# Will this change to a Trainium2 kernel pass its check?

The kernel runs 3 model parts in a row (wavlm, owsm, tinymoe) on the 8 cores of one Trainium2 chip. It is written with Tile and Bass and kept as a source tree under src/, which a build step joins into one file. The check builds it, runs it in the instruction-level simulator with the race detector on, and compares the outputs with a reference. The source before the change passes.

## The change

~~~diff
--- a/src/owsm/load.py
+++ b/src/owsm/load.py
@@ -57,8 +57,9 @@
     load_bias(cx, t)
 def load_wo(cx, t):
     cx.stream.rows(t, WO, cx.ins["owsm_w_o"][:, :])
-def load_wout(cx, t):
-    cx.stream.rows(t, WOUT, cx.ins["owsm_w_out"][:, :])
+def load_wout(cx, t, half):
+    rows = KT * P
+    cx.stream.rows(t, WOUT[2 * half : 2 * half + 2], cx.ins["owsm_w_out"][rows * half : rows * (half + 1), :])
 def load_merge(cx, t, branch):
     at = cx.nc.sync.snap(cx.pid % 2 * (HALF * P) + branch * KT * P)
     cx.stream.rows(t, [MERGE[branch]], cx.ins["owsm_w_merge"][bass.ds(at, HALF * P), :])
--- a/src/owsm/plan.py
+++ b/src/owsm/plan.py
@@ -36,7 +36,6 @@
     book = Book("attn", attn_start)
     t.put(book, **{n: ([P, KT // 2, D // 2], BF) for n in WO + WOUT})
     t.put(book, **{n: ([P, HALF, D], BF) for n in MERGE})
-    t.put(Book("attn", 8 * 1024), toep32=([32, HEADS, SPAN + 96], BF))
     book = Book("ffn")
     t.put(book, **{n: ([P, KT // 2, HID // 2], BF) for n in UP})
     t.put(book, **{n: ([P, KT // 2, D], BF) for n in DOWN})
@@ -53,7 +52,7 @@
     )
     keep("norm_x", NormTiles(t, book, "nx", KT, OWN))
     t.put(book, y1=([OWN, D], BF))
-    t.put(Book("own", 2 * HALF * MERGE_TAPS * P * 2), stat=([1, 2, TOK], F32))
+    t.put(Book("own", 2 * HALF * MERGE_TAPS * P * 2), stat=([1, 2, TOK], F32), toep32=([32, HEADS, SPAN + 96], BF))
     book = Book("work", work_start)
     t.put(
         book,
--- a/src/schedule.py
+++ b/src/schedule.py
@@ -65,6 +65,8 @@
     w_load.load_rows(cx, w)
     o_load.load_vectors(cx, o)
     t_load.load_vectors(cx, t)
+    o_load.load_first(cx, o)
+    o_load.load_qkv(cx, o)
     o_prep.clear(cx, o)
     w_load.turn_tokens(cx, w)
     w.pack.turn(7)
@@ -78,8 +80,7 @@
     w_load.turn_own(cx, w)
     warm(cx, 7, 13)
     cx.stream.after(w_attend.take_mix(cx, w))
-    o_load.load_first(cx, o)
-    o_load.load_wo(cx, o)
+    w_load.load_down(cx, w)
     one, zero = w_out.out_proj(cx, w, 1, 3, 4, 6), w_out.out_proj(cx, w, 0, 1, 2)
     step(one, 3)
     warm(cx, 6, 1)
@@ -103,8 +104,8 @@
     finish(o_prep.prepare(cx, o), t_load.tables(cx, t))
     step(ups)
     cx.stream.after(cx.last_mm)
-    o_load.load_qkv(cx, o)
-    t_load.load_past(cx, t, "keys")
+    o_load.load_wo(cx, o)
+    o_load.load_wout(cx, o, 0)
     finish(ups)
     f1.activate(1)
     f0.activate(0)
@@ -117,7 +118,8 @@
     last = w_ffn.last_norm(cx, w, 1, f1, 0)
     step(last)
     cx.stream.after(cx.last_mm)
-    o_load.load_wout(cx, o)
+    o_load.load_wout(cx, o, 1)
+    t_load.load_past(cx, t, "keys")
     weave(last, downs)
     weave(o_hand.take_over(cx, o, w.y0T[:, :, W_OWN + PART :], 0), downs)
     finish(downs)
--- a/src/wavlm/load.py
+++ b/src/wavlm/load.py
@@ -53,8 +53,9 @@
     ins, s = cx.ins, cx.stream
     wo = ins["wavlm_w_o"][:, :].rearrange("(j r) n -> r j n", r=W)
     s.load([t.wo2[:], t.wo1[:]], [(t.wo2[:], wo[0:P]), (t.wo1[0:64], wo[P:W, 0:2]), (t.wo1[64:P], wo[P:W, 2:4])])
-    s.rows(t, UP, ins["wavlm_w_up"][:, :], cut=1)
-    s.rows(t, DOWN, ins["wavlm_w_down"][:, :])
+    s.rows(t, UP, ins["wavlm_w_up"][:, :])
+def load_down(cx, t):
+    cx.stream.rows(t, DOWN, cx.ins["wavlm_w_down"][:, :])
 def turn_tokens(cx, t):
     for i in range(QT):
         ps = cx.arena.bank(i, "w_xT_ps", BF)
~~~

## Review

Nothing has been printed yet besides the change, which moves load_first, load_qkv, load_wo, load_wout and load_past in src/schedule.py and shifts toep32 to another book in src/owsm/plan.py. What does src/owsm/plan.py place in which book, and at what offsets?

~~~text
$ cat -n src/owsm/plan.py | sed -n '1,80p'
1	from src.common.arena import Book, Plan
2	from src.common.hw import BF, CORES, F32, P
3	from src.common.norm import NormTiles
4	from src.common.pack import Pack
5	from src.owsm.config import D, HALF, HEADS, HID, KT, MERGE_TAPS, OWN, PAD, QT, SEEN, SPAN, TAPS, TOK, WIDE
6	WO = ["wo0", "wo1"]
7	WOUT = ["wout0", "wout1", "wout2", "wout3"]
8	MERGE = ["merge0", "merge1"]
9	UP = ["up0", "up1"]
10	DOWN = ["down0", "down1"]
11	def make_plan(cx, swap_start, attn_start, work_start):
12	    t = Plan(cx.arena, "o_")
13	    keep = t.__dict__.__setitem__
14	    book = Book("mid")
15	    t.put(
16	        book,
17	        wqkv=([P, KT, 3 * P], BF),
18	        win=([P, KT, 4 * P], BF),
19	        toep=([P, HEADS, SPAN], BF),
20	        xmine=([P, SEEN, OWN], BF),
21	        q0=([P, TOK], BF),
22	        q1=([P, TOK], BF),
23	        k=([P, TOK], BF),
24	        vT=([P, TOK], BF),
25	        v=([P, QT, P], BF),
26	        gate=([P, 2, TOK + 2], BF),
27	        val=([P, 2, TOK], BF),
28	        dev=([P, 2, TOK], BF),
29	        root=([P, TOK], F32),
30	        norm=([P, 2, TOK + 2 * PAD], BF),
31	        diag=([P, 2, TAPS, P], BF),
32	        parts=([P, 3, TOK + 2], BF),
33	    )
34	    t.put(book, **{f"prob{i}": ([P, TOK], BF) for i in range(3)})
35	    t.put(book, **{f"probT{i}": ([P, QT, P], BF) for i in range(3)})
36	    book = Book("attn", attn_start)
37	    t.put(book, **{n: ([P, KT // 2, D // 2], BF) for n in WO + WOUT})
38	    t.put(book, **{n: ([P, HALF, D], BF) for n in MERGE})
39	    t.put(Book("attn", 8 * 1024), toep32=([32, HEADS, SPAN + 96], BF))
40	    book = Book("ffn")
41	    t.put(book, **{n: ([P, KT // 2, HID // 2], BF) for n in UP})
42	    t.put(book, **{n: ([P, KT // 2, D], BF) for n in DOWN})
43	    book = Book("own")
44	    t.put(
45	        book,
46	        mdiag=([P, 2 * HALF, MERGE_TAPS, P], BF),
47	        part=([P, KT, OWN], BF),
48	        x2=([P, KT, OWN], BF),
49	        h=([P, KT, OWN], BF),
50	        hid=([P, KT, 2, OWN], BF),
51	        fpart=([P, KT, OWN], BF),
52	        y1T=([P, KT, OWN], BF),
53	    )
54	    keep("norm_x", NormTiles(t, book, "nx", KT, OWN))
55	    t.put(book, y1=([OWN, D], BF))
56	    t.put(Book("own", 2 * HALF * MERGE_TAPS * P * 2), stat=([1, 2, TOK], F32))
57	    book = Book("work", work_start)
58	    t.put(
59	        book,
60	        sendm=([P, CORES, 2, WIDE], BF),
61	        sendg=([P, CORES, 2, 2, WIDE], BF),
62	        pair=([P, 2 * HALF, 2, WIDE], BF),
63	        m=([P, 2 * HALF, 2, OWN], BF),
64	    )
65	    book = Book("swap", swap_start)
66	    t.put(
67	        book,
68	        xh=([P, CORES, SEEN, OWN], BF),
69	        stats=([CORES, 2, TOK], F32),
70	        mixes=([P, CORES, 2, WIDE], BF),
71	        gateds=([P, CORES, 2, 2, WIDE], BF),
72	        back=([P, KT, OWN], BF),
73	        hpeer=([P, KT, OWN], BF),
74	        fback=([P, KT, OWN], BF),
75	    )
76	    keep("swap_end", book.at)
77	    book = cx.const_book
78	    t.put(
79	        book,
80	        bias=([P, 7], F32),
~~~

src/owsm/plan.py showed six WO and WOUT tiles first in book attn from attn_start, toep32 at attn byte 8192 before the change, and stat in own after mdiag, where toep32 follows it now. In src/schedule.py, in which order do the loads and the phases run up to line 109?

~~~text
$ cat -n src/schedule.py | sed -n '30,109p'
30	from src.wavlm.config import D as W_D
31	from src.wavlm.config import OWN as W_OWN
32	from src.wavlm.config import PART
33	from src.wavlm.plan import make_plan as w_plan
34	ORDERED = {getattr(mybir.EngineType, e) for e in ("PE", "Activation", "DVE", "SP")}
35	TRANSFERS = ["w_mix", "w_ffn1_x", "w_ffn1_y", "w_ffn0_x", "w_ffn0_y", "w_y1", "w_y0"]
36	TRANSFERS += ["o_x", "o_stats", "o_mix", "o_gated0", "o_gated1", "o_merge", "o_ffn_x", "o_ffn_y", "o_y1", "t_x", "t_parts"]
37	def run(tc, ins, outs):
38	    with tc.manual_schedule(engines=ORDERED):
39	        cx = Ctx(tc, ins, outs)
40	        w = w_plan(cx)
41	        o = o_plan(cx, w.swap_end, w.after_out, w.after_y0)
42	        t = t_plan(cx, o.swap_end)
43	        open_exchange(cx, w, o, t)
44	        f0 = wavlm(cx, w, o, t)
45	        owsm(cx, w, o, t, f0)
46	        tinymoe(cx, w, o, t, f0)
47	    cx.close()
48	def open_exchange(cx, w, o, t):
49	    dram = cx.nc.dram_tensor
50	    y0 = [dram(f"y0_block{b}", [CORES - 1, W_OWN, W_D], BF) for b in range(2)]
51	    w.__dict__["y0_all"] = [y[:, :, :] for y in y0]
52	    o.__dict__["y1_all"] = dram("y1_rows", [CORES - 1, O_OWN, O_D], BF)[:, :, :]
53	    cx.nc.gpsimd.memset(t.parts[:], 0.0)
54	    tiles = [w.got, w.peer0, w.peer1, w.back0, w.back1, o.xh, o.stats, o.mixes, o.gateds, o.back, o.hpeer, o.fback, t.hroot, t.parts]
55	    cx.exchange = Exchange(cx, [x[:] for x in tiles] + w.y0_all + [o.y1_all], TRANSFERS)
56	def wavlm(cx, w, o, t):
57	    warm(cx, 7, 15)
58	    w_load.clear(cx, w)
59	    w_load.load_inputs(cx, w)
60	    w_load.load_vectors(cx, w)
61	    use(cx, "exp")
62	    w_load.spread_bias(cx, w)
63	    w_load.load_own(cx, w)
64	    w_load.load_weights(cx, w)
65	    w_load.load_rows(cx, w)
66	    o_load.load_vectors(cx, o)
67	    t_load.load_vectors(cx, t)
68	    o_prep.clear(cx, o)
69	    w_load.turn_tokens(cx, w)
70	    w.pack.turn(7)
71	    w_qkv.two_heads(cx, w)
72	    w_qkv.third_head(cx, w)
73	    attention = w_attend.attend(cx, w)
74	    step(attention)
75	    w_qkv.values(cx, w)
76	    finish(attention)
77	    w_attend.send_mix(cx, w)
78	    w_load.turn_own(cx, w)
79	    warm(cx, 7, 13)
80	    cx.stream.after(w_attend.take_mix(cx, w))
81	    o_load.load_first(cx, o)
82	    o_load.load_wo(cx, o)
83	    one, zero = w_out.out_proj(cx, w, 1, 3, 4, 6), w_out.out_proj(cx, w, 0, 1, 2)
84	    step(one, 3)
85	    warm(cx, 6, 1)
86	    step(one)
87	    step(zero)
88	    step(one)
89	    step(zero)
90	    warm(cx, 6, 4)
91	    finish(one)
92	    f1 = w_ffn.make_ffn(cx, w, 1, ((0, 5), (6, 7)), (4, 3))
93	    f1.give_tokens()
94	    finish(f1.ups(0), zero)
95	    use(cx, "gelu")
96	    f1.activate(0)
97	    f0 = w_ffn.make_ffn(cx, w, 0, ((1, 2), (6, 7)), (2, 3))
98	    f0.give_tokens()
99	    ups = f1.ups(1)
100	    finish(f0.ups(0))
101	    for bank, pack in zip((3, 4, 5), (o.vec, o.tapvec, t.vec)):
102	        pack.turn(bank)
103	    finish(o_prep.prepare(cx, o), t_load.tables(cx, t))
104	    step(ups)
105	    cx.stream.after(cx.last_mm)
106	    o_load.load_qkv(cx, o)
107	    t_load.load_past(cx, t, "keys")
108	    finish(ups)
109	    f1.activate(1)
~~~

Lines 56 to 109 of src/schedule.py gave the order up to f1.activate(1): load_first and load_wo follow stream.after(take_mix) at line 80, load_qkv follows stream.after(cx.last_mm) at line 105. What order follows from line 109, and where do load_wout and load_merge stand?

~~~text
$ cat -n src/schedule.py | sed -n '109,188p'
109	    f1.activate(1)
110	    f0.activate(0)
111	    finish(f1.downs(1))
112	    f1.give_sums()
113	    finish(f1.downs(0), f0.ups(1))
114	    f0.activate(1)
115	    use(cx, "exp")
116	    downs = f0.downs(1, each=18)
117	    last = w_ffn.last_norm(cx, w, 1, f1, 0)
118	    step(last)
119	    cx.stream.after(cx.last_mm)
120	    o_load.load_wout(cx, o)
121	    weave(last, downs)
122	    weave(o_hand.take_over(cx, o, w.y0T[:, :, W_OWN + PART :], 0), downs)
123	    finish(downs)
124	    f0.give_sums()
125	    return f0
126	def owsm(cx, w, o, t, f0):
127	    own = w.y0T[:, :, W_OWN + PART :]
128	    finish(o_prep.fold_inputs(cx, o, 4), o_prep.fold_qkv(cx, o, 5), f0.downs(0))
129	    f0.park(w.parked)
130	    warm(cx, 3, 4)
131	    use(cx, "gelu")
132	    o_load.spread_bias(cx, o)
133	    inputs = o_cgmlp.inputs(cx, o, (6, 7, 0, 1))
134	    step(inputs)
135	    cx.stream.after(cx.last_mm)
136	    finish(inputs)
137	    o_load.load_merge(cx, o, 0)
138	    o_load.load_merge(cx, o, 1)
139	    o_load.load_ffn(cx, o)
140	    use(cx, "exp")
141	    o_attend.queries_keys(cx, o, (2, 3))
142	    outputs = [w_finish.turn_back(cx, w, 1, 0)]
143	    weave(o_cgmlp.local_stats(cx, o, 4), o_attend.values(cx, o, (5, 6)))
144	    finish(*outputs)
145	    attention, norm = o_attend.attend(cx, o, 5), o_cgmlp.norm_values(cx, o, (6, 7))
146	    finish(attention)
147	    o_win.send_mix(cx, o)
148	    finish(norm)
149	    gate = o_cgmlp.gate(cx, o, (6, 7))
150	    for f in range(2):
151	        step(gate)
152	        o_win.send_gated(cx, o, f)
153	    finish(o_merge.attention_branch(cx, o, 0))
154	    o_merge.smooth(cx, o, 0, 1)
155	    gated = o_merge.gated_branch(cx, o, 2)
156	    step(gated)
157	    cx.stream.after(cx.last_mm)
158	    t_load.load_weights(cx, t)
159	    finish(gated)
160	    o_merge.smooth(cx, o, 1, 3)
161	    merge = o_merge.merge(cx, o, own, (4, 5))
162	    step(merge)
163	    keys = t_load.turn_keys(cx, t, (0, 1))
164	    step(keys, 4)
165	    finish(merge)
166	    weave(o_mlp.norm(cx, o, 4), keys)
167	    use(cx, "silu")
168	    f = o_mlp.make_ffn(cx, o, ((2,), (3,)), (6, 7))
169	    f.give_tokens()
170	    finish(f.ups(0), t_load.fold(cx, t))
171	    f.activate(0)
172	    finish(f.ups(1))
173	    f.activate(1)
174	    finish(f.downs(1))
175	    f.give_sums()
176	    use(cx, "exp")
177	    finish(f.downs(0), keys)
178	    cx.nc.scalar.copy(o.y1T[:], f.finish())
179	def tinymoe(cx, w, o, t, f0):
180	    t_qkv.norm_input(cx, t, o.y1T[:, :, 0:SEQ])
181	    o_mlp.turn_back(cx, o, 6)
182	    finish(w_ffn.last_norm(cx, w, 0, f0, 3))
183	    warm(cx, 7, 3)
184	    t_qkv.project_new(cx, t)
185	    cx.stream.after(cx.last_mm)
186	    t_load.load_past(cx, t, "vals")
187	    t_load.load_out(cx, t)
188	    w_finish.store(cx, w, 1, cx.last_mm)
~~~

Lines 116 to 140 of src/schedule.py put load_wout after the stream.after at line 119, and load_merge after inputs at lines 137 and 138. In src/wavlm/plan.py, which WavLM tiles are placed in the books mid, attn, ffn and own?

~~~text
$ cat -n src/wavlm/plan.py | sed -n '1,80p'
1	from src.common.arena import Book, Plan
2	from src.common.hw import BF, F32, P
3	from src.common.norm import NormTiles
4	from src.common.pack import Pack
5	from src.wavlm.config import BLOCK, D, HEADS, HID, HT, KT, OWN, PART, QT, SPAN, TAIL, W
6	UP = [f"up{i}" for i in range(KT // 2)]
7	DOWN = [f"down{i}" for i in range(HT // 4)]
8	def make_plan(cx):
9	    t = Plan(cx.arena, "w_")
10	    book = Book("attn")
11	    t.put(
12	        book,
13	        wo2=([P, 4, D], BF),
14	        wo1=([P, 2, D], BF),
15	        own=([P, D], BF),
16	        ownT=([P, KT, 2 * OWN], BF),
17	        mixT2=([P, QT, P], BF),
18	        mixT1=([P, QT, 2, 2, PART], BF),
19	    )
20	    keep(t, "after_out", book.at)
21	    t.put(
22	        book,
23	        xT=([P, KT, BLOCK], BF),
24	        wq=([P, KT, W], BF),
25	        wk=([P, KT, W], BF),
26	        wv=([P, KT, W], BF),
27	        wqk2=([P, KT, P], BF),
28	        q0=([P, BLOCK], BF),
29	        q1=([P, BLOCK], BF),
30	        q2=([P, BLOCK], BF),
31	        k01=([P, BLOCK], BF),
32	        k2=([P, BLOCK], BF),
33	        v=([P, QT, W], BF),
34	        bv=([P, W], BF),
35	        head=([P, HEADS, BLOCK], BF),
36	        tail=([P, HEADS, SPAN], BF),
37	        send=([P, QT, W], BF),
38	    )
39	    mark = book.at
40	    t.put(book, **{f"x{i}_": ([P, D], BF) for i in range(QT)})
41	    book.at = mark
42	    t.put(book, **{f"prob{i}": ([P, BLOCK], BF) for i in range(3)})
43	    t.put(book, **{f"probT{i}": ([P, QT, P], BF) for i in range(3)})
44	    book = Book("mid")
45	    t.put(book, head32=([32, HEADS, BLOCK + 96], BF), tail32=([32, HEADS, SPAN + 6 * TAIL], BF))
46	    keep(t, "x", [t.fresh(f"x{i}_") for i in range(QT)])
47	    book = Book("ffn")
48	    t.put(book, **{name: ([P, 2, HID // 2], BF) for name in UP})
49	    t.put(book, **{name: ([P, 4, D], BF) for name in DOWN})
50	    book = Book("work")
51	    t.put(book, y0T=([P, KT, 2 * OWN], BF), y0=([OWN, 2, D], BF))
52	    keep(t, "after_y0", book.at)
53	    for b in "10":
54	        t.put(
55	            book,
56	            **{
57	                "pre" + b: ([P, KT, OWN], BF),
58	                "x" + b: ([P, KT, OWN], BF),
59	                "hid" + b: ([P, HT, 2, OWN], BF),
60	                "part" + b: ([P, KT, OWN], BF),
61	                "post" + b: ([P, KT, OWN], BF),
62	            },
63	        )
64	        keep(t, "norm" + b, NormTiles(t, book, "n" + b, KT, OWN))
65	    t.put(book, parked=([P, KT, OWN], F32))
66	    book = Book("swap")
67	    t.put(book, got=([P, QT, W], BF))
68	    for b in "01":
69	        t.put(book, **{"peer" + b: ([P, KT, OWN], BF), "back" + b: ([P, KT, OWN], BF)})
70	    keep(t, "swap_end", book.at)
71	    book = cx.const_book
72	    t.put(
73	        book,
74	        bo_rows=([KT, P], BF),
75	        bup_rows=([HT, P], BF),
76	        bdown_rows=([KT, P], BF),
77	        mx=([P, HEADS * QT], F32),
78	        sm=([P, HEADS * QT], F32),
79	    )
80	    keep(t, "pack", Pack(cx, book, "wvec", 28))
~~~

src/wavlm/plan.py lines 44 and 45 put head32 and tail32 first in mid, where wqkv and win also start, and lines 9 to 43 fill attn with the wo2 to probT tiles. In src/common/arena.py, how are books given bytes?

~~~text
$ cat -n src/common/arena.py | sed -n '1,80p'
1	from contextlib import ExitStack
2	from dataclasses import dataclass
3	from concourse import bass
4	from src.common.hw import BANK, F32, P, size_of
5	KB = 1024
6	SIZES = {
7	    "const": 10.5,
8	    "swap": 24,
9	    "attn": 54,
10	    "ffn": 36.5,
11	    "work": 21.5,
12	    "mid": 46,
13	    "own": 15,
14	}
15	REGIONS, _at = {}, 0
16	for _name, _kb in SIZES.items():
17	    REGIONS[_name] = (int(_at * KB), int(_kb * KB))
18	    _at += _kb
19	class Book:
20	    def __init__(self, region, start=0):
21	        self.base, self.size = REGIONS[region]
22	        self.at, self.region = start, region
23	    def take(self, shape, dtype):
24	        n = size_of(dtype)
25	        for d in shape[1:]:
26	            n *= d
27	        n = -(-n // 32) * 32
28	        here = self.at
29	        self.at += n
30	        assert self.at <= self.size, f"region {self.region}: {self.at} of {self.size} bytes"
31	        return self.base + here
32	@dataclass
33	class Slot:
34	    offset: int
35	    shape: tuple
36	    dtype: object
37	class Arena:
38	    def __init__(self, tc):
39	        self.tc, self.stack = tc, ExitStack()
40	        self.sbuf = self.stack.enter_context(tc.tile_pool(name="arena", bufs=1))
41	        self.psum = self.stack.enter_context(tc.tile_pool(name="banks", bufs=1, space=bass.MemoryType.PSUM))
42	    def tile(self, slot, name):
43	        return self.sbuf.tile(list(slot.shape), slot.dtype, name=name, offset=slot.offset)
44	    def bank(self, i, name, dtype=F32, banks=1):
45	        cols = banks * BANK // size_of(dtype)
46	        return self.psum.tile([P, cols], dtype, name=name, offset=i * BANK)
47	    def close(self):
48	        self.stack.close()
49	class Plan:
50	    def __init__(self, arena, prefix):
51	        self.__dict__.update(arena=arena, prefix=prefix, slots={})
52	    def put(self, book, **tiles):
53	        for name, (shape, dtype) in tiles.items():
54	            self.slots[name] = Slot(book.take(shape, dtype), shape, dtype)
55	    def fresh(self, name):
56	        return self.arena.tile(self.slots[name], self.prefix + name)
57	    def __getattr__(self, name):
58	        if name not in self.slots:
59	            raise AttributeError(name)
60	        self.__dict__[name] = self.fresh(name)
61	        return self.__dict__[name]
~~~

src/common/arena.py showed that the books' tiles are placed at fixed offsets in one SBUF pool; what orders a new tile over an older one was not shown. The lines of src/schedule.py and src/wavlm/plan.py already read do not show what the moved OWSM loaders write, which src/owsm/load.py holds. Which tiles do load_first, load_qkv, load_wo and load_wout write, and does anything else in the file use toep32?

~~~text
$ cat -n src/owsm/load.py | sed -n '1,80p'
1	import numpy as np
2	from concourse import bass
3	from src.common.hw import CORES, P
4	from src.common.toeplitz import base_rows, spread_rows
5	from src.owsm.config import HALF, KT, MLP, WIDE
6	from src.owsm.plan import DOWN, MERGE, UP, WO, WOUT
7	def load_vectors(cx, t):
8	    ins, nc = cx.ins, cx.nc
9	    for key in ("g_a", "b_a", "g_g", "b_g", "b_q", "b_k", "b_v", "g_s", "b_s", "g_m", "b_m"):
10	        t.vec.add(key, ins["owsm_" + key][:])
11	    for half in range(2):
12	        at = nc.sync.snap(cx.pid * 256 + half * MLP)
13	        t.vec.add(f"b_in{half}", ins["owsm_b_in"][bass.ds(at, 256)])
14	    t.tapvec.add("taps", ins["owsm_taps"][:, :].rearrange("j f -> (j f)"))
15	    merge = ins["owsm_merge_taps"]
16	    for j in range(3):
17	        for branch in range(2):
18	            at = nc.sync.snap(cx.pid % 2 * (HALF * P) + branch * KT * P)
19	            t.tapvec.add(f"merge{j}{branch}", merge[j, bass.ds(at, HALF * P)])
20	    tiles = [t.vec.tiles.rows, t.tapvec.tiles.rows]
21	    loads = t.vec.loads + t.tapvec.loads
22	    for name, key in (("mb_rows", "b_merge"), ("bo_rows", "b_o"), ("bout_rows", "b_out"), ("bup_rows", "b_mup"), ("bdown_rows", "b_mdown")):
23	        tile = getattr(t, name)
24	        tiles.append(tile)
25	        loads.append((tile[:], ins["owsm_" + key][:].rearrange("(r c) -> r c", c=P)))
26	    table = np.ones((CORES, 2, WIDE), np.float32)
27	    for core in range(CORES):
28	        for u, owner in enumerate((core, core ^ 1)):
29	            table[core, u, 0] = owner > 0
30	            table[core, u, -1] = owner < CORES - 1
31	    table = nc.inline_tensor(table.reshape(CORES, 2 * WIDE), name="owsm_edges")
32	    tiles.append(t.mask)
33	    mask = t.mask[:].rearrange("p u n -> p (u n)")
34	    loads.append((mask, table[bass.ds(cx.pid, 1), :].to_broadcast([HALF, 2 * WIDE])))
35	    cx.stream.load([x[:] for x in tiles], loads)
36	def load_bias(cx, t):
37	    base = t.toep32
38	    cx.stream.load([base[:]], [(base[:], base_rows(cx.ins["owsm_pos_bias"], 0, 1, 32, base.shape[2]))])
39	def spread_bias(cx, t):
40	    v = cx.nc.vector.tensor_copy
41	    spread_rows((v, v, v, v), t.toep[:], t.toep32[:], 32)
42	def load_first(cx, t):
43	    nc, ins, s = cx.nc, cx.ins, cx.stream
44	    pairs = []
45	    for half in range(2):
46	        at = nc.sync.snap(cx.pid * 256 + half * MLP)
47	        cols = ins["owsm_w_in"][:, bass.ds(at, 256)].rearrange("(k p) n -> p k n", p=P)
48	        pairs += [(t.win[:, k : k + 4, half * 256 : (half + 1) * 256], cols[:, k : k + 4, :]) for k in (0, 4)]
49	    s.load([t.win[:]], pairs)
50	def load_qkv(cx, t):
51	    ins, s = cx.ins, cx.stream
52	    pairs = []
53	    for i, key in enumerate("qkv"):
54	        w = ins["owsm_w_" + key][:, :].rearrange("(k p) n -> p k n", p=P)
55	        pairs += [(t.wqkv[:, k : k + 4, i * P : (i + 1) * P], w[:, k : k + 4, :]) for k in (0, 4)]
56	    s.load([t.wqkv[:]], pairs)
57	    load_bias(cx, t)
58	def load_wo(cx, t):
59	    cx.stream.rows(t, WO, cx.ins["owsm_w_o"][:, :])
60	def load_wout(cx, t):
61	    cx.stream.rows(t, WOUT, cx.ins["owsm_w_out"][:, :])
62	def load_merge(cx, t, branch):
63	    at = cx.nc.sync.snap(cx.pid % 2 * (HALF * P) + branch * KT * P)
64	    cx.stream.rows(t, [MERGE[branch]], cx.ins["owsm_w_merge"][bass.ds(at, HALF * P), :])
65	def load_ffn(cx, t):
66	    cx.stream.rows(t, UP, cx.ins["owsm_w_mup"][:, :])
67	    cx.stream.rows(t, DOWN, cx.ins["owsm_w_mdown"][:, :])
~~~

src/owsm/load.py lines 36 to 57 showed load_qkv filling wqkv and toep32, load_first win. In src/wavlm/load.py, which loads and copies touch head32, tail32, UP and DOWN ahead of the moved loads?

~~~text
$ cat -n src/wavlm/load.py | sed -n '1,80p'
1	from concourse import bass
2	from src.common.hw import BF, P
3	from src.common.mm import transpose_tiles
4	from src.common.toeplitz import base_rows, spread_rows
5	from src.wavlm.config import BLOCK, D, KT, OWN, PART, QT, TAIL, W
6	from src.wavlm.plan import DOWN, UP
7	def clear(cx, t):
8	    m = cx.nc.vector.memset
9	    m(t.q0[64:128, :], 0.0)
10	    m(t.q1[0:64, :], 0.0)
11	    m(t.q2[64:128, :], 0.0)
12	    m(t.k2[64:128, :], 0.0)
13	    m(t.bv[:], 0.0)
14	def load_inputs(cx, t):
15	    nc, ins, s = cx.nc, cx.ins, cx.stream
16	    load_bias(cx, t)
17	    block = nc.sync.snap(cx.pid // 4 * BLOCK)
18	    rows = ins["wavlm_x"][bass.ds(block, BLOCK), :].rearrange("(t p) d -> p t d", p=P)
19	    for i in range(QT):
20	        s.load([t.x[i][:]], [(t.x[i][:], rows[:, i, :])])
21	    for tile, key in ((t.wq, "w_q"), (t.wk, "w_k"), (t.wv, "w_v")):
22	        s.load([tile[:]], [(tile[:], ins["wavlm_" + key][:, :].rearrange("(p k) n -> p k n", k=KT))])
23	def load_bias(cx, t):
24	    bias = cx.ins["wavlm_pos_bias"]
25	    cx.stream.load([t.head32[:]], [(t.head32[:], base_rows(bias, 896, 1, 32, t.head32.shape[2]))], cx.nc.scalar)
26	    pairs = [(t.tail32[PART * c : PART * (c + 1)], base_rows(bias, BLOCK + TAIL * c, 1, PART, t.tail32.shape[2])) for c in range(2)]
27	    cx.stream.load([t.tail32[:]], pairs, cx.nc.scalar)
28	def spread_bias(cx, t):
29	    v, a, p = cx.nc.vector.tensor_copy, cx.nc.scalar.copy, cx.nc.gpsimd.tensor_copy
30	    spread_rows((v, v, v, v), t.head[:], t.head32[:], 32)
31	    spread_rows((a, a, p, p), t.tail[:], t.tail32[:], 2 * TAIL)
32	def load_vectors(cx, t):
33	    ins = cx.ins
34	    for key in ("b_q", "b_k", "g_a", "b_a", "g_m", "b_m"):
35	        t.pack.add(key, ins["wavlm_" + key][:])
36	    loads = list(t.pack.loads)
37	    tiles = [t.pack.tiles.rows, t.bv]
38	    loads.append((t.bv[0:1, :], ins["wavlm_b_v"][:].rearrange("(r c) -> r c", r=1)))
39	    cx.stream.load([x[:] for x in tiles], loads, cx.nc.scalar)
40	def load_rows(cx, t):
41	    tiles = ((t.bo_rows, "b_o"), (t.bup_rows, "b_up"), (t.bdown_rows, "b_down"))
42	    pairs = [(tile[:], cx.ins["wavlm_" + key][:].rearrange("(r c) -> r c", c=P)) for tile, key in tiles]
43	    cx.stream.load([tile[:] for tile, _ in tiles], pairs)
44	def load_own(cx, t):
45	    nc, x = cx.nc, cx.ins["wavlm_x"]
46	    pairs = []
47	    for b in range(2):
48	        at = b * OWN
49	        for first, n, row in ((cx.pid * PART + b * BLOCK, PART, at), (cx.pid * TAIL + b * BLOCK + P, TAIL, at + PART)):
50	            pairs.append((t.own[row : row + n, :], x[bass.ds(nc.sync.snap(first), n), :]))
51	    cx.stream.load([t.own[:]], pairs)
52	def load_weights(cx, t):
53	    ins, s = cx.ins, cx.stream
54	    wo = ins["wavlm_w_o"][:, :].rearrange("(j r) n -> r j n", r=W)
55	    s.load([t.wo2[:], t.wo1[:]], [(t.wo2[:], wo[0:P]), (t.wo1[0:64], wo[P:W, 0:2]), (t.wo1[64:P], wo[P:W, 2:4])])
56	    s.rows(t, UP, ins["wavlm_w_up"][:, :], cut=1)
57	    s.rows(t, DOWN, ins["wavlm_w_down"][:, :])
58	def turn_tokens(cx, t):
59	    for i in range(QT):
60	        ps = cx.arena.bank(i, "w_xT_ps", BF)
61	        transpose_tiles(cx, [ps[:, k * P : (k + 1) * P] for k in range(KT)], [t.x[i][:, k::KT] for k in range(KT)])
62	        src = ps[:, 0:D].rearrange("p (k n) -> p k n", k=KT)
63	        cx.nc.vector.tensor_copy(t.xT[:, :, i * P : (i + 1) * P], src)
64	def turn_own(cx, t):
65	    ps = cx.arena.bank(7, "w_ownT_ps", BF)
66	    transpose_tiles(cx, [ps[:, k * P : (k + 1) * P] for k in range(KT)], [t.own[:, k * P : (k + 1) * P] for k in range(KT)])
67	    cx.nc.vector.tensor_copy(t.ownT[:].rearrange("p k n -> p (k n)"), ps[:, 0:D])
~~~

src/wavlm/load.py lines 25 to 31 showed head32 and tail32 filled from the scalar queue and read by copies on vector, scalar and gpsimd in spread_bias. What are the numbers in src/owsm/config.py that size toep32, stat and the tiles of own?

~~~text
$ grep -rnE = src/owsm/config.py
1:D, TOK, HID, MLP = 1024, 384, 2048, 2048
2:KT = D // 128
3:SEEN = 6
4:REPEAT = [0, 1, 2, 3, 4, 5, 0, 1]
5:HD, HEADS = 64, 2
6:QT = TOK // 128
7:OWN = TOK // 8
8:WIDE = OWN + 2
9:HALF = KT // 2
10:TAPS, MERGE_TAPS = 9, 3
11:PAD = TAPS // 2
12:SPAN = 640
13:SCALE = 0.125
14:EIGHT = ("core_a", "core_b", "hbm")
15:SHARDS = {
~~~

src/owsm/config.py gives HEADS 2, SPAN 640, KT 8, HALF 4, MERGE_TAPS 3, TOK 384, OWN 48: mdiag takes 6144 bytes and stat 2*384*4 = 3072, so toep32 lies at 9216 with 2*736*2 = 2944 bytes, up to 12160 of own. Which lines of src/owsm touch the tiles of own (mdiag, stat, part, x2, h, hid, fpart, y1T, norm_x, y1)?

~~~text
$ grep -rnE 'mdiag|\.stat\b|t\.part\b|\.x2|t\.h\b|\.hid\b|fpart|y1T|norm_x|\.y1\b' src
src/tinymoe/qkv.py:12:    nc.vector.tensor_tensor(t.h[:], x, over(t.r[:], SEEN), ALU.mult)
src/tinymoe/qkv.py:13:    cx.exchange.from_root("t_x", *(x[:].rearrange("p k n -> p (k n)") for x in (t.hroot, t.h)))
src/schedule.py:178:    cx.nc.scalar.copy(o.y1T[:], f.finish())
src/schedule.py:180:    t_qkv.norm_input(cx, t, o.y1T[:, :, 0:SEQ])
src/schedule.py:194:    t_finish.add_up(cx, t, o.y1T[:, :, 0:SEQ])
src/common/pair_ffn.py:44:            self.cx.nc.scalar.activation(self.hid[:, first : first + count, side, :], self.open.pop((side, g)), self.act)
src/common/pair_ffn.py:52:        hid = [self.hid[:, k, side, :] for k in range(len(self.down))]
src/owsm/handover.py:10:    yield from layer_norm(cx, Narrow(t.norm_x), y0T, REPEAT, D, t.xmine[:], bank)
src/owsm/cgmlp.py:22:    nc.scalar.copy(t.stat[:, 0, :], sums[0:1, :])
src/owsm/cgmlp.py:27:    s, q = t.stat[:, 0, :], t.stat[:, 1, :]
src/owsm/cgmlp.py:30:    cx.exchange.gather("o_stats", *(x[:].rearrange("r s n -> r (s n)") for x in (t.stats, t.stat)), "R o f -> S (R o) f")
src/owsm/mlp.py:12:        x=t.h[:],
src/owsm/mlp.py:13:        residual=t.x2[:],
src/owsm/mlp.py:15:        hid=t.hid,
src/owsm/mlp.py:16:        part=t.fpart,
src/owsm/mlp.py:28:    return layer_norm(cx, t.norm_x, t.x2[:], range(KT), D, t.h[:], bank, t.vec.all("g_m"), t.vec.all("b_m"))
src/owsm/mlp.py:31:    transpose_tiles(cx, [ps[0:OWN, k * P : (k + 1) * P] for k in range(KT)], [t.y1T[:, k, :] for k in range(KT)])
src/owsm/mlp.py:32:    cx.nc.vector.tensor_copy(t.y1[:], ps[0:OWN, :])
src/owsm/mlp.py:33:    cx.exchange.to_root("o_y1", t.y1_all, lambda r: t.y1_all[r - 1], t.y1[:])
src/owsm/mlp.py:36:    cx.nc.sync.dma_start(out=rows[0:OWN], in_=t.y1[:])
src/owsm/merge.py:24:        convolve(cx, ps[:, i], t.mdiag[:, first + i], lambda j: t.pair[:, first + i, :, j : j + OWN], start=i == 0)
src/owsm/merge.py:30:    cx.nc.vector.tensor_copy(t.part[:], ps)
src/owsm/merge.py:31:    cx.exchange.swap("o_merge", t.back[:], t.part[:])
src/owsm/merge.py:39:    cx.nc.scalar.copy(t.x2[:], ps)
src/owsm/plan.py:46:        mdiag=([P, 2 * HALF, MERGE_TAPS, P], BF),
src/owsm/plan.py:51:        fpart=([P, KT, OWN], BF),
src/owsm/plan.py:52:        y1T=([P, KT, OWN], BF),
src/owsm/plan.py:54:    keep("norm_x", NormTiles(t, book, "nx", KT, OWN))
src/owsm/prepare.py:24:            yield from diagonals(cx, t.mdiag[:, branch * HALF + f], [t.tapvec.col(f"merge{j}{branch}", f) for j in range(MERGE_TAPS)])
~~~

The grep showed src/owsm/handover.py line 10 using norm_x, which lies in own, inside take_over at line 122 of src/schedule.py, ahead of spread_bias at line 132 that still reads toep32. What sizes and order of tiles does NormTiles in src/common/norm.py place, and when is each created?

~~~text
$ cat -n src/common/norm.py | sed -n '1,75p'
1	from src.common.hw import ACT, ALU, BF, F32, P
2	from src.common.mm import mm, over
3	def column_sums(cx, out, tiles):
4	    for i, t in enumerate(tiles):
5	        mm(cx, out, cx.consts.ones[:], t, start=i == 0, stop=i == len(tiles) - 1)
6	def centre(cx, out, z, sums, count):
7	    m = z.shape[1]
8	    cx.nc.vector.scalar_tensor_tensor(out, over(sums, m), -1.0 / count, z, ALU.mult, ALU.add)
9	def inverse_root(cx, out, sums, count, eps):
10	    cx.nc.scalar.activation(out, sums, ACT.Ln, bias=eps, scale=1.0 / count)
11	    cx.nc.scalar.activation(out, out, ACT.Exp, scale=-0.5)
12	class NormTiles:
13	    def __init__(self, plan, book, name, m, n):
14	        plan.put(book, **{name + "_c": ([P, m, n], BF), name + "_sq": ([P, m, n], BF), name + "_r": ([P, n], F32)})
15	        self.plan, self.name = plan, name
16	    def get(self, part):
17	        return self.plan.fresh(self.name + part)
18	def layer_norm(cx, tiles, z, order, count, out, bank, gain=None, bias=None):
19	    nc = cx.nc
20	    m, n = z.shape[1], z.shape[2]
21	    c, sq, r = tiles.get("_c"), tiles.get("_sq"), tiles.get("_r")
22	    ps = cx.arena.bank(bank, "ln_sums")
23	    column_sums(cx, ps[:, 0:n], [z[:, t, :] for t in order])
24	    yield
25	    centre(cx, c[:], z, ps[:, 0:n], count)
26	    nc.vector.tensor_tensor(sq[:], c[:], c[:], ALU.mult)
27	    ps = cx.arena.bank(bank, "ln_vars")
28	    column_sums(cx, ps[:, 0:n], [sq[:, t, :] for t in order])
29	    yield
30	    inverse_root(cx, r[:], ps[:, 0:n], count, cx.consts.eps[:, 0:1])
31	    nc.vector.tensor_tensor(out if gain is None else c[:], c[:], over(r[:], m), ALU.mult)
32	    if gain is not None:
33	        for t in range(m):
34	            g, b = gain[:, t : t + 1], bias[:, t : t + 1]
35	            if t % 2:
36	                nc.scalar.activation(out[:, t, :], c[:, t, :], ACT.Identity, bias=b, scale=g)
37	            else:
38	                nc.vector.tensor_scalar(out[:, t, :], c[:, t, :], g, b, ALU.mult, ALU.add)
39	    yield
~~~

src/common/norm.py put nx_c first, of 8*48*2 = 768 bytes; after mdiag 6144, part, x2, h 768 each, hid 1536, fpart and y1T 768 each it starts at 11520, inside toep32 (9216 to 12160). The grep pointed to src/owsm/handover.py line 10 as a user of norm_x before spread_bias. Which parts of norm_x does Narrow hand to layer_norm, and which steps come before and after in take_over?

~~~text
$ cat -n src/owsm/handover.py | sed -n '1,40p'
1	from src.common.norm import layer_norm
2	from src.owsm.config import D, REPEAT, SEEN
3	class Narrow:
4	    def __init__(self, tiles):
5	        self.tiles = tiles
6	    def get(self, part):
7	        tile = self.tiles.get(part)
8	        return tile if part == "_r" else tile[:, 0:SEEN, :]
9	def take_over(cx, t, y0T, bank):
10	    yield from layer_norm(cx, Narrow(t.norm_x), y0T, REPEAT, D, t.xmine[:], bank)
11	    out = t.xh[:].rearrange("p r f n -> p r (f n)")
12	    cx.exchange.gather("o_x", out, t.xmine[:].rearrange("p f n -> p (f n)"), "R p f -> S p R f")
13	def seen(t, k):
14	    return t.xh[:, :, k, :]
~~~

In take_over, centre writes nx_c on vector (src/owsm/handover.py 10, src/common/norm.py 8 and 25). src/common/arena.py left open what orders a new tile over an older one. What does Tile do when a tile with offset= is allocated over one still to be read?

~~~text
$ grep -rnE 'offset=|overlapping tile|overlaps? a tile|released tile|use after' docs/trainium-docs/programming-models/02-tile.md
(library or docs, not printed)
~~~

The grep pointed to docs/trainium-docs/programming-models/02-tile.md lines 48 to 65: among tiles placed with offset=, the first write of one is held back until any tile that was written before it on shared bytes has been used for the last time. Does the build refuse the cycle between nx_c and toep32?

## Verdict

1. The change moves toep32 from attn byte 8192 to own, behind stat: 6144 + 3072 = 9216, up to 12160 with its 2944 bytes. load_qkv now fills it before the WavLM attention.
2. In own, nx_c starts at 6144 + 3*768 + 1536 + 2*768 = 11520 and ends at 12288 (src/owsm/plan.py 43 to 54, src/common/norm.py 14). It shares bytes 11520 to 12160 with toep32.
3. src/schedule.py line 122 runs take_over; centre writes nx_c on vector (src/owsm/handover.py 10, src/common/norm.py 8 and 25). The last reads of toep32 are the four vector copies of spread_bias at line 132 (src/owsm/load.py 40 and 41).
4. Before, toep32 shared no byte with nx_c. Now the first write of nx_c waits for the last use of toep32, the earlier written tile, while DVE order (line 34) puts that use behind the write: a cycle. This weighs most.
5. Mid: wqkv and win start where head32 and tail32 lie, whose copies are traced at line 62; Tile adds that wait.

Forecast: deadlock.

## The check

~~~text
tile_stack_wavlm_owsm_tinymoe.py: 42 modules, 1767 lines
E   concourse.bass_interp.DeadlockException: Deadlock detected!
E   Tile o_nx_c_2344 (needed by I-2374, InstTensorScalarPtr from src/common/norm.py:8) is waiting for a slot of tag 'offset=208640 bytes=768 bufs=1 align_bytes=32' of pool 'arena' (bufs=1); live tiles on the bytes of that tag's free slots: o_toep32_341.
E   If tiles on the same bytes must be live at the same time, give one of them other bytes, for example with offset= or a larger ring window.
Core 0 deadlocked waiting for tile slot o_nx_c_2344 (space=SB, bytes=98304, tag=Some("offset=208640 bytes=768 bufs=1 align_bytes=32_arena_97")) in I-2374
(cores stuck: [0]; every core's waits and its program are in check.log)
1 failed
~~~

## Finding the cause

The build names the wait: nx_c waits for the slot bytes still held by toep32, in the instruction of src/common/norm.py line 8, as the verdict had it. Does a separate own book for toep32, starting at 6144 on the bytes of stat and ending at 9088, remove the shared bytes and let the check pass?

The changed stat line of src/owsm/plan.py puts toep32 behind stat, at own bytes 9216 (6144 + 3072) to 12160, while nx_c spans 11520 to 12288. load_qkv fills toep32 early in src/schedule.py; then take_over, traced in wavlm(), writes nx_c on the vector engine through centre; only afterwards owsm() traces spread_bias, whose four vector copies read toep32. The vector engine keeps traced order, so the write waits for reads that stand behind it. Bytes 6144 to 9088 lie behind mdiag and ahead of nx_c; stat there is first written in local_stats, traced after spread_bias, and part, x2, h and hid belong to the later merge and feed-forward phases.

~~~diff
--- a/src/owsm/plan.py
+++ b/src/owsm/plan.py
@@ -52,7 +52,8 @@
     )
     keep("norm_x", NormTiles(t, book, "nx", KT, OWN))
     t.put(book, y1=([OWN, D], BF))
-    t.put(Book("own", 2 * HALF * MERGE_TAPS * P * 2), stat=([1, 2, TOK], F32), toep32=([32, HEADS, SPAN + 96], BF))
+    t.put(Book("own", 2 * HALF * MERGE_TAPS * P * 2), stat=([1, 2, TOK], F32))
+    t.put(Book("own", 2 * HALF * MERGE_TAPS * P * 2), toep32=([32, HEADS, SPAN + 96], BF))
     book = Book("work", work_start)
     t.put(
         book,
~~~

The build likely no longer finds the cycle: take_over writes nx_c from byte 11520, past the end of toep32 at 9088, and stat takes over those bytes after spread_bias. The simulator then likely runs without a race and the outputs match the reference.

~~~text
tile_stack_wavlm_owsm_tinymoe.py: 42 modules, 1768 lines
Relative error of output 0 in the simulator: 5.339e-03
Relative error of output 1 in the simulator: 7.684e-03
Relative error of output 2 in the simulator: 8.363e-03
1 passed
~~~

## Why

The changed src/owsm/plan.py put toep32 in own at bytes 9216 to 12160, while nx_c begins at 11520. In src/schedule.py, load_qkv fills toep32 before take_over writes nx_c on the vector engine, and the vector copies of spread_bias that read toep32 are traced after take_over. The build stopped with o_nx_c waiting for bytes on which o_toep32 was live; in DVE's traced order those reads stand behind the write. The patch that followed moved only toep32, to 6144 to 9088, kept the moved loads, and passed; the failing placement was not run with the old load order.

In these runs, the build failed where nx_c, whose first write is traced between toep32's load and its last reads, shared bytes with toep32, and the check passed where the two lay on separate bytes.

Read before the verdict: src/owsm/plan.py:1-80, src/schedule.py:30-109, src/schedule.py:109-188, src/wavlm/plan.py:1-80, src/common/arena.py:1-80, src/owsm/load.py:1-80, src/wavlm/load.py:1-80, src/common/norm.py:1-75, src/owsm/handover.py:1-40.
